# Will this change to a Trainium2 kernel pass its check?

The kernel runs 3 model parts in a row (pe, gru, lumina) on the 8 cores of one Trainium2 chip. It is written with Tile and Bass and kept as a source tree under src/, which a build step joins into one file. The check builds it, runs it in the instruction-level simulator with the race detector on, and compares the outputs with a reference. The source before the change passes.

## The change

~~~diff
--- a/src/pe/layer.py
+++ b/src/pe/layer.py
@@ -55,6 +55,7 @@
     attention.run(k, projected, s, after_maxes)
     read = mod.keep(k, k.mod)
     k.pe.after(k.dve, read)
+    k.x.departed(k.sp, k.x.sent)
     for key, out, in_ in down[4:]:
         k.stream.push(key, out, in_, [(k.pe, k.mod)])
     h2 = output.run(k, own[0].mark, lambda count: warm(k, banks.of("warm_wo"), count))
~~~

## Review

The diff adds a call of k.x.departed on k.sp with k.x.sent in src/pe/layer.py, between a wait of k.pe on k.dve and the pushes of down[4:]. Where is departed defined, where is sent advanced, and who else calls departed?

~~~text
$ grep -rnE 'departed|\.sent\b|arrived\(' src
src/pe/output.py:28:        k.x.arrived(k.pe, f"mix{j}")
src/pe/output.py:47:    k.x.arrived(k.pe, "mix2")
src/pe/layer.py:66:        k.x.departed(line, k.x.sent)
src/schedule.py:38:        k.x.arrived(k.pool, "nall")
src/schedule.py:49:        k.x.arrived(k.pool, "att1")
src/schedule.py:54:            out.arrived(k, k.sp)
src/schedule.py:55:        k.x.arrived(k.sp, "h2b")
src/schedule.py:62:        k.x.departed(k.pool, k.x.sent)
src/schedule.py:63:        y2[0].arrived(k, k.sp)
src/schedule.py:66:        y2[1].arrived(k, k.sp)
src/common/stream.py:11:            self.arrived(self.sp, i - most)
src/common/stream.py:24:            self.arrived(line, i)
src/common/stream.py:25:    def arrived(self, line, i):
src/common/results.py:13:    def arrived(self, k, line):
src/common/results.py:15:            k.x.arrived(line, key)
src/common/exchange.py:4:        self.left, self.sent = tc.alloc_semaphore("exchange_left"), 0
src/common/exchange.py:8:            self.arrived(*behind)
src/common/exchange.py:11:        self.sent += self.nc.gpsimd.remote_dma_broadcast_local_sem_inc
src/common/exchange.py:13:        return self.sent
src/common/exchange.py:18:    def arrived(self, line, key):
src/common/exchange.py:23:    def departed(self, line, sent):
src/lumina/reduce.py:9:    k.x.departed(line, k.send_free)
src/lumina/reduce.py:21:    k.x.arrived(k.pe, f"{key}{half}")
src/lumina/mlp.py:16:            k.x.arrived(k.pe, ("h2a", "h2b")[c // 6])
src/lumina/mlp.py:30:    k.send_free = k.x.sent
src/lumina/project.py:57:    k.x.arrived(k.pe, "nall")
src/lumina/mod.py:38:    k.x.arrived(k.dve, "mod")
~~~

The grep places departed at src/common/exchange.py:23 and the advance of sent at line 11; other callers are src/pe/layer.py:66, src/schedule.py:62 and src/lumina/reduce.py:9. On which semaphore and count does departed wait, and who must trigger the sends that are counted?

~~~text
$ cat -n src/common/exchange.py | sed -n '1,45p'
1	class Exchange:
2	    def __init__(self, tc, nc):
3	        self.tc, self.nc = tc, nc
4	        self.left, self.sent = tc.alloc_semaphore("exchange_left"), 0
5	        self.came = {}
6	    def send(self, key, dst, src, behind=None, **pattern):
7	        if behind:
8	            self.arrived(*behind)
9	        sem = self.tc.alloc_semaphore(f"came_{key}")
10	        self.nc.gpsimd.remote_dma_broadcast_einops(dst, src, sem, self.left, **pattern)
11	        self.sent += self.nc.gpsimd.remote_dma_broadcast_local_sem_inc
12	        self.came[key] = (sem, 16)
13	        return self.sent
14	    def gather(self, key, dst, src, behind=None):
15	        return self.send(key, dst, src, behind, repeat="R p f -> S p R f")
16	    def scatter(self, key, dst, src, behind=None):
17	        return self.send(key, dst, src, behind, rearrange="R p S f -> S p R f")
18	    def arrived(self, line, key):
19	        sem, value = self.came[key]
20	        if line.seen.get(key, 0) < value:
21	            line.e.wait_ge(sem, value)
22	            line.seen[key] = value
23	    def departed(self, line, sent):
24	        if line.seen.get("left", 0) < sent:
25	            line.e.wait_ge(self.left, sent)
26	            line.seen["left"] = sent
~~~

departed waits on the one shared semaphore exchange_left for the build-time total of sends, and skips the wait when line.seen already holds that total; sends go out on gpsimd. In src/pe/layer.py, what stands before and after the new line in build order?

~~~text
$ cat -n src/pe/layer.py | sed -n '1,80p'
1	from src.common import banks, consts, tables, vectors
2	from src.common.lines import Batch
3	from src.common.warm import warm
4	from src.gru import layer as gru_layer
5	from src.lumina import layer as lumina_layer
6	from src.lumina import load as lumina_load
7	from src.lumina import mod
8	from src.pe import attention, first, load, mlp, output, project
9	from src.pe.config import TILES
10	class Loads:
11	    def __init__(self, k):
12	        tc = k.tc
13	        self.early, self.late, self.consts, self.qkv = (Batch(tc, n) for n in ("early", "late", "consts", "qkv"))
14	        self.angles, self.own = Batch(tc, "angles"), Batch(tc, "own")
15	        self.x = [Batch(tc, f"x{t}") for t in range(TILES)]
16	def start(k):
17	    loads = Loads(k)
18	    load.x_and_weights(k, loads.x, loads.qkv)
19	    consts.load(k, loads.consts)
20	    tables.use(k, tables.GATES)
21	    vectors.load_early(k, loads.early)
22	    load.angles(k, loads.angles)
23	    vectors.load_late(k, loads.late)
24	    return loads
25	def run(k):
26	    nc, sb = k.nc, k.sb
27	    loads = start(k)
28	    loads.x[TILES - 1].done(k.sp)
29	    up, down = load.up_weights(k), load.down_weights(k)
30	    for key, out, in_ in (*load.output_weights(k), *up[:6]):
31	        k.stream.push(key, out, in_)
32	    projected, s = first.run(k, loads)
33	    k.pe.after(k.act, projected.tables)
34	    k.cols = vectors.turn(k, loads.late, project.BANK_SPARE)
35	    silu = mod.condition(k, (k.pool, k.cols))
36	    own = []
37	    def load_behind_projections():
38	        k.sp.after(k.pe, projected.last)
39	        k.sp.after(k.pe, projected.turns[2, 0].turned)
40	        k.sp.after(k.dve, projected.turns[2, 0].raw)
41	        k.pool.after(k.dve, projected.turns[2, 0].raw)
42	        k.sp.after(k.pool, k.pool.mark(nc.gpsimd.memset(sb.pe_xo[:, 1], 0.0)))
43	        load.own_rows(k, loads.own)
44	        for key, out, in_ in (*lumina_load.mod_weights(k), *up[6:], *down[:4]):
45	            k.stream.push(key, out, in_)
46	    projected.late[1] = load_behind_projections
47	    def after_maxes():
48	        own.append(output.Own(k, loads.own, s.max_ring.read[s.max_ring.count - 1]))
49	        def column(j):
50	            k.mod = mod.columns(k, silu, (j,))
51	        calls = [lambda j=j: column(j) for j in range(9)]
52	        for i, call in enumerate(own[0].calls()):
53	            calls.insert(2 * i, call)
54	        return calls
55	    attention.run(k, projected, s, after_maxes)
56	    read = mod.keep(k, k.mod)
57	    k.pe.after(k.dve, read)
58	    for key, out, in_ in down[4:]:
59	        k.stream.push(key, out, in_, [(k.pe, k.mod)])
60	    h2 = output.run(k, own[0].mark, lambda count: warm(k, banks.of("warm_wo"), count))
61	    tables.use(k, tables.GELU)
62	    mod.send(k, read, h2)
63	    act, x2_mark = mlp.up(k, h2)
64	    tables.use(k, tables.GATES)
65	    for line in (k.act, k.dve):
66	        k.x.departed(line, k.x.sent)
67	    gru_layer.prefetch(k, lumina_load.projection_weights(k))
68	    lumina_layer.prefetch_early(k)
69	    k.gains = mod.gains(k)
70	    entry = gru_layer.Entry(k, gru_layer.small_loads(k, [(k.pe, k.wo_done)]))
71	    angles = lumina_layer.Angles(k)
72	    return mlp.down(k, act, x2_mark, entry.chunk), entry, angles
~~~

The new line stands after attention.run (55) and before down[4:] (58), while mod.send and output.run come later; those lines do not show what k.sp carries later or which sends precede. In the attention.run that line 55 calls, which sends are issued, and on what do they wait?

~~~text
$ cat -n src/pe/attention.py | sed -n '36,112p'
36	            k.dve.after(*s.max_ring.read[s.max_ring.count - 1])
37	            marks.append(k.dve.mark(nc.vector.reduce_max(out=m, in_=sb.pe_m2[:, h, 0:tiles], axis=AXIS.X)))
38	    def finish():
39	        s.rows[job] = softmax.max_rows(k, m, marks[0], tiles, s.max_ring, sb.pe_qa[64:65, h, t0 : t0 + n], k.dve)
40	    return [lambda t=t: unit(t, 0) for t in range(tiles)], [lambda t=t: unit(t, 1) for t in range(tiles)], finish
41	def units_of(job):
42	    tiles = 512 // CHUNKS[job[0]][3]
43	    return [(job, t, tiles) for t in range(0, TILES, tiles)]
44	def score(k, s, job, t, tiles):
45	    sb, (j, h) = k.sb, job
46	    _, _, t0, n, _, _ = CHUNKS[j]
47	    probs = (sb.pe_PT0, sb.pe_PT1)[h]
48	    if t == 0:
49	        k.pe.after(k.dve, s.rows[job])
50	    free = (k.pe, s.weighed.get((j - 1, h, t + tiles - 1)))
51	    keys = [sb.pe_ka[:, h, u * P : (u + 1) * P] for u in range(t, t + tiles)]
52	    s.scored[job, t] = softmax.score_unit(k, s.score_ring, sb.pe_qa[:, h, t0 : t0 + n], keys, n, SCALE, probs[:, t : t + tiles, 0:n], free)
53	def value(k, s, job, t, tiles):
54	    sb, (j, h) = k.sb, job
55	    n = CHUNKS[j][3]
56	    probs = (sb.pe_PT0, sb.pe_PT1)[h]
57	    if t == 0:
58	        k.pe.after(k.dve, s.divided.get((j - 1, h)))
59	    for u in range(t, t + tiles):
60	        s.weighed[j, h, u] = softmax.value_unit(k, sb.bank(BANKS_OUT[h])[:, 0:n], sb.pe_va[:, u, h * P : h * P + P], probs[:, u, 0:n], s.scored[job, t], u == 0, u == TILES - 1)
61	def invert(k, s, job):
62	    sb, (j, h) = k.sb, job
63	    n = CHUNKS[j][3]
64	    mine, sums = softmax.halves(h == 1)
65	    k.act.after(k.pe, s.weighed[j, h, TILES - 1])
66	    k.act.after(k.dve, s.divided.get((j - 1, h)))
67	    k.act.chain(softmax.log(k, sb.pe_ln[mine, 0:n], sb.bank(BANKS_OUT[h])[sums, 0:n]))
68	    s.inverse[job] = k.act.mark(softmax.inverse(k, sb.pe_rl[mine, 0:n], sb.pe_ln[mine, 0:n]))
69	def divide(k, s, job):
70	    sb, (j, h) = k.sb, job
71	    _, _, _, n, each, own = CHUNKS[j]
72	    mine = softmax.halves(h == 1)[0]
73	    src = sb.bank(BANKS_OUT[h])[mine, 0:n].rearrange("p (c w) -> p c w", w=each)
74	    rec = sb.pe_rl[mine, 0:n].rearrange("p (c w) -> p c w", w=each)
75	    k.dve.after(k.act, s.inverse[job])
76	    s.divided[job] = k.dve.mark(k.nc.vector.tensor_mul(sb.pe_mix[mine, :, own : own + each], src, rec))
77	    if h == 1:
78	        k.pool.after(k.dve, s.divided[job])
79	        k.x.scatter(f"mix{j}", sb.pe_mixall[:, :, own : own + each], sb.pe_mix[:, :, own : own + each])
80	def begin(k, p, n):
81	    for which in range(2):
82	        p.turns[0, which].hold(k.pe)
83	    k.pe.after(k.pool, p.blank)
84	    k.pe.after(k.act, n.copied[TILES - 1])
85	    return State(k)
86	def run(k, p, s, after_maxes):
87	    for i in (1, 2):
88	        p.turns[i, 1].hold(k.pe)
89	    for which in range(2):
90	        k.pe.after(k.act, p.raw[2, which])
91	    k.pe.after(*s.early_ring.read[s.early_ring.count - 1])
92	    tables.use(k, tables.ATTENTION)
93	    maxes = s.maxes
94	    units = [unit for job in JOBS for unit in units_of(job)]
95	    later, last = {}, []
96	    for call in p.beside:
97	        maxes.pop(0)()
98	        call()
99	    beside = len(maxes)
100	    for i in range(len(units) + 2 + LATER[-1]):
101	        if i < len(units):
102	            score(k, s, *units[i])
103	        if i in p.late:
104	            p.late[i]()
105	        while maxes and len(maxes) > beside - (i + 1) * beside / (len(units) - SPARE):
106	            maxes.pop(0)()
107	            if not maxes:
108	                last = after_maxes()
109	        if last:
110	            last.pop(0)()
111	        if 2 <= i < len(units) + 2:
112	            job, t, tiles = units[i - 2]
~~~

divide sends each mix chunk at src/pe/attention.py:79 after k.pool waits on DVE (78). Hazards: mod.send, later in layer.py, may raise exchange_left before k.sp's wait is met; k.sp may block loads the sends need. In src/lumina/mod.py, is the mod send tied to k.sp or to an arrival?

~~~text
$ cat -n src/lumina/mod.py | sed -n '1,60p'
1	from src.common import banks, vectors
2	from src.common.names import ACT, P
3	from src.lumina.config import GAIN_A, GAIN_M, KC, SHIFT_A
4	BANK = banks.of("mod")
5	def vector(k, which, c=0, count=1):
6	    at = KC * which + c
7	    return k.sb.l_mod[:, :, :].rearrange("p r j -> p (r j)")[:, at : at + count]
8	def condition(k, cols):
9	    nc, sb = k.nc, k.sb
10	    cond = vectors.col(k, "lumina_cond", 0, KC)
11	    k.act.after(*cols)
12	    k.pool.after(*cols)
13	    k.pool.after(k.act, k.act.mark(nc.scalar.activation(out=sb.l_th[:, :], in_=cond, func=ACT.Tanh, scale=0.5)))
14	    k.pool.chain(nc.gpsimd.tensor_mul(sb.l_c0[:, :], sb.l_th[:, :], cond))
15	    k.pool.chain(nc.gpsimd.tensor_add(sb.l_c0[:, :], sb.l_c0[:, :], cond))
16	    return k.pool.mark(nc.gpsimd.tensor_scalar_mul(sb.l_silu[:, :], sb.l_c0[:, :], 0.5))
17	def chunk(k, j, silu):
18	    nc, sb = k.nc, k.sb
19	    k.pe.after(k.pool, silu)
20	    for i in range(3):
21	        k.stream.wait(k.pe, f"l_mod{i}")
22	    for c in range(KC):
23	        inst = nc.tensor.matmul(sb.bank(BANK)[:, j : j + 1], lhsT=sb.l_w_mod[:, c, j * P : (j + 1) * P], rhs=sb.l_silu[:, c : c + 1], start=(c == 0), stop=(c == KC - 1))
24	    return inst
25	def columns(k, silu, blocks):
26	    for j in blocks:
27	        inst = chunk(k, j, silu)
28	    return k.pe.mark(inst)
29	def keep(k, mark):
30	    k.dve.after(k.pe, mark)
31	    return k.dve.mark(k.nc.vector.tensor_add(k.sb.l_modown[:, :], k.sb.bank(BANK)[:, 0:9], vectors.col(k, "lumina_b_mod", 0, 9)))
32	def send(k, read, past):
33	    for line, m in (*past, (k.dve, read)):
34	        k.pool.after(line, m)
35	    k.x.gather("mod", k.sb.l_mod[:, :, :], k.sb.l_modown[:, :])
36	def gains(k):
37	    nc, sb = k.nc, k.sb
38	    k.x.arrived(k.dve, "mod")
39	    nc.vector.tensor_copy(sb.l_sh[:, :], vector(k, SHIFT_A, 0, KC))
40	    nc.vector.tensor_scalar_add(sb.l_g1[:, :], vector(k, GAIN_A, 0, KC), 1.0)
41	    return k.dve.mark(nc.vector.tensor_scalar_add(sb.l_g2[:, :], vector(k, GAIN_M, 0, KC), 1.0))
~~~

mod.send, lines 32 to 35, passes no behind, and k.pool waits for the marks of past and for DVE's read. layer.py line 62 passes h2, from output.run. In src/pe/output.py, on what does h2 rest, and does any of it depend on k.sp after its new wait?

~~~text
$ cat -n src/pe/output.py | sed -n '1,80p'
1	from src.common import banks, consts, norm, vectors
2	from src.common.names import ALU, P
3	from src.pe.config import EPS, KC, OWN, WIDTH
4	BANKS, BANK_B, BANKS_OWN, BANKS_NORM, BANKS_NORM_B = (banks.of(name) for name in ("wo", "wo_b", "own", "norm", "norm_b"))
5	A, B = slice(0, P), slice(P, OWN)
6	class Own:
7	    def __init__(self, k, batch, free):
8	        self.k = k
9	        batch.done(k.pe)
10	        k.pe.after(*free)
11	    def calls(self):
12	        return [lambda i=i: self.quarter(i) for i in range(4)]
13	    def quarter(self, i):
14	        k, nc, sb, half = self.k, self.k.nc, self.k.sb, i // 2
15	        ps = sb.bank_bf(BANKS_OWN[half])[:, 0 : 4 * OWN].rearrange("p (k t) -> p k t", k=4)
16	        for c in (2 * i, 2 * i + 1):
17	            nc.tensor.transpose(ps[:, c % 4, 0:P], sb.pe_xo[:, 0, c * P : (c + 1) * P], sb.k_ident[:, :])
18	            inst = nc.tensor.transpose(ps[:, c % 4, P:OWN], sb.pe_xo[:, 1, c * P : (c + 1) * P], sb.k_ident[:, 0:32])
19	        if i % 2:
20	            k.dve.after(k.pe, k.pe.mark(inst))
21	            k.dve.after(k.pool, k.cols)
22	            rows = slice(4 * half, 4 * half + 4)
23	            bias = sb.v_bols[:, rows].unsqueeze(2).broadcast_to([P, 4, OWN])
24	            self.mark = k.dve.mark(nc.vector.tensor_tensor(out=sb.pe_x2e[:, rows], in0=ps, in1=bias, op=ALU.add))
25	def first_tokens(k, x_mark):
26	    nc, sb = k.nc, k.sb
27	    for j in range(2):
28	        k.x.arrived(k.pe, f"mix{j}")
29	    for i in range(2):
30	        k.stream.wait(k.pe, f"w_o{i}")
31	    k.pe.after(k.dve, x_mark)
32	    k.dve.after(k.dve, x_mark)
33	    read, parts = {}, []
34	    for m in range(KC):
35	        ps = sb.bank(BANKS[m % 4])[:, 0:P]
36	        k.pe.after(k.dve, read.get(m - 4))
37	        for r in range(KC):
38	            inst = nc.tensor.matmul(ps, lhsT=sb.w_o[:, r, m * P : (m + 1) * P], rhs=sb.pe_mixall[:, r, A], start=(r == 0), stop=(r == KC - 1))
39	        k.dve.after(k.pe, k.pe.mark(inst))
40	        x = sb.pe_x2e[:, m, A]
41	        read[m] = k.dve.mark(nc.vector.scalar_tensor_tensor(out=x, in0=ps, scalar=vectors.col(k, "pe_ls_a", m), in1=x, op0=ALU.mult, op1=ALU.add))
42	        k.act.after(k.dve, read[m])
43	        parts.append((sb.pe_x2b[:, m, A], k.act, k.act.mark(nc.scalar.copy(sb.pe_x2b[:, m, A], x))))
44	    return read[KC - 1], parts
45	def last_tokens(k):
46	    nc, sb = k.nc, k.sb
47	    k.x.arrived(k.pe, "mix2")
48	    n = OWN - P
49	    ps = sb.bank(BANK_B)[:, 0 : KC * n].rearrange("p (m t) -> p m t", t=n)
50	    for m in range(KC):
51	        for r in range(KC):
52	            w = sb.w_o[:, r, m * P : (m + 1) * P]
53	            inst = nc.tensor.matmul(ps[:, m], lhsT=w, rhs=sb.pe_mixall[:, r, B], start=m + r == 0, stop=r == KC - 1, skip_group_check=True)
54	    k.wo_done = k.pe.mark(inst)
55	    k.dve.after(k.pe, k.wo_done)
56	    x, t, scale = sb.pe_x2e[:, :, B], sb.pe_cb[:, :, :], vectors.col(k, "pe_ls_a", 0, KC).unsqueeze(2).broadcast_to([P, KC, n])
57	    k.dve.chain(nc.vector.tensor_mul(t, ps, scale))
58	    mark = k.dve.mark(nc.vector.tensor_add(x, t, x))
59	    k.act.after(k.dve, mark)
60	    return mark, (k.act, k.act.mark(nc.scalar.copy(sb.pe_x2b[:, :, B], x)))
61	def run(k, x_mark, warm):
62	    sb, eps = k.sb, consts.eps(k, EPS)
63	    mark, parts = first_tokens(k, x_mark)
64	    (last_mark, rounded), ready = last_tokens(k), []
65	    first = norm.feature_norm(
66	        k, sb.pe_x2e[:, :, A], mark, parts, sb.pe_c[:, :, :], sb.pe_sq[:, :, A], sb.pe_rstd[:, 1, A], sb.pe_rstd[:, 0, A], KC, P, WIDTH,
67	        eps, BANKS_NORM, sb.pe_h2[:, :, A], lambda i: vectors.col(k, "pe_g_m", i), lambda i: vectors.col(k, "pe_b_m", i),
68	    )
69	    next(first)
70	    last = norm.short_norm(
71	        k, last_mark, sb.pe_x2e[:, :, B], sb.pe_x2b[:, :, B], rounded, sb.pe_cb[:, :, :], sb.pe_sq[:, :, B], sb.pe_rstd[:, 1, B], sb.pe_rstd[:, 0, B], KC, OWN - P,
72	        WIDTH, eps, BANKS_NORM_B, sb.pe_h2[:, :, B], vectors.col(k, "pe_g_m", 0, KC), vectors.col(k, "pe_b_m", 0, KC), lambda i, m: ready.append((k.dve, m)),
73	    )
74	    next(last)
75	    next(first)
76	    warm(3)
77	    next(last)
78	    warm(5)
79	    marks = norm.finish(first)
80	    norm.finish(last)
~~~

h2 rests on last_tokens, where k.pe waits for arrival of mix2 (line 47); lines 1 to 80 show no wait on exchange_left and none for a load of down[4:]. The first grep placed k.stream's waits in src/common/stream.py. Does push issue at once on k.sp, or can a load the output needs land behind the new wait?

~~~text
$ cat -n src/common/stream.py | sed -n '1,45p'
1	LANES = 6
2	class Stream:
3	    def __init__(self, tc, sp):
4	        self.sp = sp
5	        self.sems = [tc.alloc_semaphore(f"stream_{i}") for i in range(LANES)]
6	        self.count = 0
7	        self.at = {}
8	    def push(self, key, out, in_, free=(), most=LANES):
9	        i, lane = self.count, self.count % LANES
10	        if i >= most:
11	            self.arrived(self.sp, i - most)
12	        for line, mark in free:
13	            self.sp.after(line, mark)
14	        self.sp.e.dma_start(out=out, in_=in_).then_inc(self.sems[lane], 16)
15	        self.at[key] = i
16	        self.count += 1
17	    def pieces(self, key, parts, free=(), most=LANES):
18	        for i, (out, in_) in enumerate(parts):
19	            self.push((key, i), out, in_, free, most)
20	        self.at[key] = self.count - 1, len(parts)
21	    def wait(self, line, key):
22	        last, count = self.at[key] if isinstance(self.at[key], tuple) else (self.at[key], 1)
23	        for i in range(max(last - count + 1, last - LANES + 1), last + 1):
24	            self.arrived(line, i)
25	    def arrived(self, line, i):
26	        lane, value = i % LANES, 16 * (i // LANES + 1)
27	        name = f"stream_{lane}"
28	        if line.seen.get(name, 0) < value:
29	            line.e.wait_ge(self.sems[lane], value)
30	            line.seen[name] = value
~~~

push issues its dma_start at once on k.sp (line 14), after the loads of earlier pushes, so no earlier load moves behind the new wait. Open: whether the mod send's increment can meet that wait early. What do the pages in docs say of unordered increments, remote sends and semaphore races?

~~~text
$ grep -rnE '[Ss]emaphore race|different increments|unordered increment|local_sem|remote_dma' docs
(library or docs, not printed)
~~~

The docs grep pointed to docs/trainium-docs/collectives.md:319 and engines/05-dma-engines.md, where the send is said to run on SDMA engines, not on iDMA; no rule on early increments showed in the matching lines. Which library lines deal with how sends from one core complete, in order or not, and with semaphore races?

~~~text
$ grep -rnE 'semaphore race|SemaphoreRace|sem_race|local_sem.*(order|race|wait)|sends?.*(complete|finish|land).*order|def remote_dma_broadcast_einops' lib/concourse
(library or docs, not printed)
~~~

That grep pointed to lib/concourse/bass.py:811 and to race_detector.pyi:42, where a SemaphoreRace class exists. In the send in bass.py, what order of completion between two sends on one core is promised?

~~~text
$ cat -n lib/concourse/bass.py | sed -n '809,876p'
(library or docs, not printed)
~~~

The wrapper in bass.py only forwards local_sem and states no completion order; it hands over to lib/concourse/bass_core_rust.pyi, at line 284. Does the race detector's stub, lib/concourse/race_detector.pyi, which defines SemaphoreRace at line 42, say which increments it counts as able to meet a wait?

~~~text
$ grep -rnE '[Ss]emaphore|increment|wait|order' lib/concourse/race_detector.pyi
(library or docs, not printed)
~~~

Lines 133 to 139 of the stub describe one call, for a DMA whose increment has not landed and for its ring positions; the matching lines state no rule for two sends. The earlier grep pointed to bass_core_rust.pyi:284, where bass.py forwards. Does the text there say whether completions of two sends from one core raise local_sem in issue order?

~~~text
$ cat -n lib/concourse/bass_core_rust.pyi | sed -n '280,355p'
(library or docs, not printed)
~~~

The stub gives signatures, no completion order, so whether sends raise exchange_left in issue order stays open and is weighed as unguarded. No line read orders mod.send behind k.sp's new wait. Does the check report that the mod send's increment can meet this wait?

## Verdict

1. The change makes k.sp wait on exchange_left for k.x.sent, before down[4:] is pushed (src/pe/layer.py:55-59).
2. exchange_left is one shared semaphore: each send raises it (src/common/exchange.py:10-11), and departed asks only for a total (23-26). At the new line that total includes the mix sends of src/pe/attention.py:79; mod.send comes later, at layer.py:62.
3. Before the change, layer.py:66 asked ACT and DVE for the total after mod.send, so the mod increment was part of the count awaited there.
4. Now k.sp waits for a total without mod. mod.send makes k.pool wait for h2's marks and DVE's read (src/lumina/mod.py:32-35), with no behind. h2 rests on PE's wait for arrival of mix2 (src/pe/output.py:47), which is a came_ semaphore and says nothing of k.sp. The lines read show no dependence of output.run on down[4:]. So the mod increment is not ordered after k.sp's wait, and could stand in for a mix increment that is still due.
5. Deadlock: push issues at once (src/common/stream.py:14), so earlier loads stay ahead of the wait, and the mix sends precede it in build order; a cycle is unlikely.
6. Memory: the change moves no tile and removes no wait.
7. Open: completion order of sends was not found in the library lines. The heaviest risk, step 4, likely comes out as a semaphore race.

Forecast: semaphore race.

## The check

~~~text
tile_stack_pe_gru_lumina.py: 47 modules, 2147 lines
E   concourse.bass_interp.WorkerRaceCondition: Worker process crashed during simulation: 1 (exit code 1), 2 (exit code 1), 3 (exit code 1), 4 (exit code 1), 5 (exit code 1), 6 (exit code 1), 7 (exit code 1), 8 (exit code 1)
E   Worker 1 raised bass_rust.SemaphoreRace: Pool (I-1892) increments semaphore 112 from 48 to 64 and is not ordered after SP (I-1608)'s wait for it >= 48, which can be met by Pool (I-1221) (incremented it to 16), Pool (I-1467) (incremented it to 32), Pool (I-1602) (incremented it to 48) and also by Pool (I-1467) (incremented it to 32), Pool (I-1602) (incremented it to 48) and this update: on hardware the wait may pass after either.
E   (The other workers' errors are in this exception's `raised`, and on stderr.)
1 failed
~~~

## Finding the cause

The check names a SemaphoreRace: Pool I-1892 raises semaphore 112 from 48 to 64 unordered after SP I-1608's wait for 48. To order the send behind that wait, a mark on k.sp or a load behind it could serve. Where are Line and its after, mark and chain defined?

~~~text
$ grep -rnE 'class |def (after|mark|chain|done|hold|__init__)|sp\.mark|pool\.mark' src/common
src/common/arena.py:16:class Arena:
src/common/arena.py:17:    def __init__(self, nc, rows):
src/common/lines.py:1:class Line:
src/common/lines.py:2:    def __init__(self, tc, engine, name):
src/common/lines.py:7:    def mark(self, inst):
src/common/lines.py:11:    def chain(self, inst):
src/common/lines.py:15:    def after(self, line, value):
src/common/lines.py:19:class Batch:
src/common/lines.py:20:    def __init__(self, tc, name):
src/common/lines.py:26:    def done(self, line):
src/common/stream.py:2:class Stream:
src/common/stream.py:3:    def __init__(self, tc, sp):
src/common/results.py:2:class Rows:
src/common/results.py:3:    def __init__(self, k, name, rows, width):
src/common/rope.py:2:class Tables:
src/common/rope.py:3:    def __init__(self, wide, bank):
src/common/rope.py:12:            spread = k.pool.mark(nc.gpsimd.tensor_copy(self.wide[:, 4 * i : 4 * i + n, h], src))
src/common/rope.py:29:class Turn:
src/common/rope.py:30:    def __init__(self, raw, turned, read):
src/common/rope.py:32:    def hold(self, line):
src/common/exchange.py:1:class Exchange:
src/common/exchange.py:2:    def __init__(self, tc, nc):
src/common/softmax.py:2:class Pass:
src/common/softmax.py:3:    def __init__(self, banks):
~~~

The check puts the race between a Pool increment, likely that of the mod send, and the wait on k.sp. The change should keep the early departed on k.sp. Where do pe_mix and the down weights stand in src?

~~~text
$ grep -rnE 'pe_mix\b|w_down|down_weights|k\.stream\.wait' src
src/main.py:32:        "lumina_w_gate": by_column, "lumina_w_up": by_column, "lumina_w_down": by_row,
src/pe/output.py:30:        k.stream.wait(k.pe, f"w_o{i}")
src/pe/layer.py:29:    up, down = load.up_weights(k), load.down_weights(k)
src/pe/mlp.py:15:            k.stream.wait(k.pe, f"w_up{j // 4}")
src/pe/mlp.py:38:                    k.stream.wait(k.pe, f"w_dn{j // 4}")
src/pe/plan.py:33:    ("pe_mix", A0 + 24768, (P, 8, 160), BF, "att", "wo"),
src/pe/attention.py:76:    s.divided[job] = k.dve.mark(k.nc.vector.tensor_mul(sb.pe_mix[mine, :, own : own + each], src, rec))
src/pe/attention.py:79:        k.x.scatter(f"mix{j}", sb.pe_mixall[:, :, own : own + each], sb.pe_mix[:, :, own : own + each])
src/pe/load.py:26:def down_weights(k):
src/pe/load.py:27:    src = k.ins["pe_w_down"][:, :].rearrange("(j p) n -> p j n", p=128)
src/gru/output.py:18:            k.stream.wait(k.pe, f"g_w_o{i}")
src/gru/steps.py:38:        k.stream.wait(k.pe, f"g_w_back{i}")
src/gru/steps.py:66:        k.stream.wait(k.pe, f"g_w_in{i}")
src/lumina/output.py:13:        k.stream.wait(k.pe, f"l_w_o{i}")
src/lumina/mlp.py:11:        k.stream.wait(k.pe, key)
src/lumina/mlp.py:32:    k.stream.wait(k.pe, "l_down")
src/lumina/mlp.py:40:            inst = nc.tensor.matmul(ps, lhsT=sb.l_w_down[:, j, m * P : (m + 1) * P], rhs=sb.l_hid[:, j], start=(j == 0), stop=(j == HC - 1))
src/lumina/plan.py:12:    ("l_w_down", W0 + 72192, (P, 4, 1536), BF, "gru", "l_down"),
src/lumina/plan.py:73:    "k_mats", "l_mod", "l_recv", "l_x2", "l_h2all", "l_w_gate", "l_w_up", "l_w_down", "l_sg", "l_hid", "l_send", "l_c2", "l_y", "l_yn",
src/lumina/mod.py:21:        k.stream.wait(k.pe, f"l_mod{i}")
src/lumina/fold.py:13:            self.k.stream.wait(line, f"l_qkv{i}")
src/lumina/load.py:19:    src = rows(k, "lumina_w_down")
src/lumina/load.py:20:    out.append(("l_down", [(sb.l_w_down[:, c, at : at + 512], src[:, c, at : at + 512]) for c in range(src.shape[1]) for at in range(0, 1536, 512)]))
~~~

Line.mark, chain and after stand in src/common/lines.py, lines 7, 11 and 15; pe_mix lies at A0 + 24768 for the phases att to wo, by src/pe/plan.py:33. What does a mark in lines.py need, and does after wait on a count that a k.sp mark could carry?

~~~text
$ cat -n src/common/lines.py | sed -n '1,40p'
1	class Line:
2	    def __init__(self, tc, engine, name):
3	        self.e, self.name = engine, name
4	        self.sem = tc.alloc_semaphore(f"line_{name}")
5	        self.n = 0
6	        self.seen = {}
7	    def mark(self, inst):
8	        inst.then_inc(self.sem, 1)
9	        self.n += 1
10	        return self.n
11	    def chain(self, inst):
12	        value = self.mark(inst)
13	        self.after(self, value)
14	        return value
15	    def after(self, line, value):
16	        if value and self.seen.get(line.name, 0) < value:
17	            self.e.wait_ge(line.sem, value)
18	            self.seen[line.name] = value
19	class Batch:
20	    def __init__(self, tc, name):
21	        self.name, self.sem, self.n = name, tc.alloc_semaphore(f"batch_{name}"), 0
22	    def load(self, engine, out, in_):
23	        engine.dma_start(out=out, in_=in_).then_inc(self.sem, 16)
24	        self.n += 16
25	        return self
26	    def done(self, line):
27	        if line.seen.get(self.name, 0) < self.n:
28	            line.e.wait_ge(self.sem, self.n)
29	            line.seen[self.name] = self.n
~~~

A mark needs an instruction that takes then_inc, and after waits on line.sem, so a k.sp mark would serve, if SP has an instruction to carry it. In src/pe/plan.py, where pe_mix stands at line 33, do down weights share its bytes, so that the new wait guards an overlay there?

~~~text
$ cat -n src/pe/plan.py | sed -n '1,70p'
1	from src.common.names import BF, F32, P
2	W_QKV, W_O, W_UP, W_DN, A0 = 4096, 10240, 26624, 92160, 157696
3	X_TILES = W_DN + 45056
4	DN_HEAD = 16
5	ROWS = (
6	    ("w_qkv", W_QKV, (P, 3, 8, P), BF, "start", "qkv"),
7	    ("w_o", W_O, (P, 8, 1024), BF, "start", "wo"),
8	    ("w_up", W_UP, (P, 8, 8, 512), BF, "start", "up"),
9	    ("w_dn", W_DN, (P, DN_HEAD, 1024), BF, "start", "down"),
10	    ("w_dn_tail", W_DN + DN_HEAD * 2048, (P, 32 - DN_HEAD, 1024), BF, "up", "down"),
11	    ("pe_x", X_TILES, (P, 10, 1024), BF, "start", "qkv"),
12	    ("pe_hT", A0, (P, 8, 1280), BF, "start", "qkv"),
13	    ("pe_hn", W_DN + 32768, (P, 4, 1024), BF, "start", "qkv"),
14	    ("pe_qb", A0 + 20736, (P, 2, 2, 512), BF, "start", "qkv"),
15	    ("pe_t1", A0 + 26624, (P, 2, 512), BF, "start", "qkv"),
16	    ("pe_t2", W_DN + 40960, (P, 2, 512), BF, "start", "qkv"),
17	    ("pe_cvb", A0 + 28672, (P, P), F32, "start", "qkv"),
18	    ("pe_qa", A0 + 29184, (P, 2, 1280), BF, "start", "att"),
19	    ("pe_ka", A0 + 34304, (P, 2, 1280), BF, "start", "att"),
20	    ("pe_va", A0 + 39424, (P, 10, 256), BF, "start", "att"),
21	    ("pe_cosT", A0 + 44544, (P, 1280), BF, "start", "qkv"),
22	    ("pe_sinT", A0 + 47104, (P, 1280), BF, "start", "qkv"),
23	    ("pe_mixall", A0 + 49664, (P, 8, 160), BF, "start", "wo"),
24	    ("v_bqkv", A0 + 53504, (1, 3, P), BF, "start", "qkv"),
25	    ("pe_angn", A0 + 52224, (P, 2, 10, 32), BF, "start", "qkv"),
26	    ("pe_angx", W_DN + 43008, (P, 8, 2, 32, 2), BF, "start", "qkv"),
27	    ("pe_PT0", A0, (P, 10, 512), BF, "att", "att"),
28	    ("pe_PT1", A0 + 10240, (P, 10, 512), BF, "att", "att"),
29	    ("pe_m2", A0 + 20480, (P, 2, 4, 2), F32, "att", "att"),
30	    ("pe_m1", A0 + 20608, (P, 2, 4), BF, "att", "att"),
31	    ("pe_ln", A0 + 20672, (P, 512), F32, "att", "att"),
32	    ("pe_rl", A0 + 22720, (P, 512), F32, "att", "att"),
33	    ("pe_mix", A0 + 24768, (P, 8, 160), BF, "att", "wo"),
34	    ("pe_xo", A0 + 44544, (P, 2, 1024), BF, "att", "att"),
35	    ("pe_x2e", W_QKV, (P, 8, 160), F32, "att", "up"),
36	    ("pe_x2", A0, (P, 8, 160), F32, "up", "down"),
37	    ("pe_x2b", A0 + 5120, (P, 8, 160), BF, "wo", "wo"),
38	    ("pe_c", A0 + 7680, (P, 8, 128), F32, "wo", "wo"),
39	    ("pe_cb", A0 + 11776, (P, 8, 32), F32, "wo", "wo"),
40	    ("pe_sq", A0 + 12800, (P, 8, 160), BF, "wo", "wo"),
41	    ("pe_h2", A0 + 15360, (P, 8, 160), BF, "wo", "up"),
42	    ("pe_rstd", A0 + 17920, (P, 2, 160), F32, "wo", "wo"),
43	    ("pe_hid", A0 + 29184, (P, 32, 160), BF, "up", "down"),
44	    ("pe_y0", A0 + 19200, (P, 8, 160), BF, "down", "l_att"),
45	    ("pe_y0n", A0 + 21760, (P, 2, 1024), BF, "down", "l_qkv"),
46	)
~~~

In plan.py pe_mix spans phases att to wo, and no down-weight row overlaps it; w_dn_tail starts at phase up. A wait of k.pool on a down[4:] load would order the mod send behind SP's wait. In src/pe/load.py, where the grep placed down_weights at line 26, what keys do its entries carry?

~~~text
$ cat -n src/pe/load.py | sed -n '1,40p'
1	from concourse import bass
2	from src.pe.config import TILES
3	from src.pe.plan import DN_HEAD
4	def x_and_weights(k, tiles, weights):
5	    names = iter(enumerate(("pe_w_q", "pe_w_k", "pe_w_v")))
6	    for t in range(TILES):
7	        tiles[t].load(k.nc.sync, k.sb.pe_x[:, t], k.ins["pe_x"][t * 128 : (t + 1) * 128, :])
8	        if t in (1, 2, 3):
9	            i, name = next(names)
10	            weights.load(k.nc.sync, k.sb.w_qkv[:, i], k.ins[name][:, :].rearrange("(p k) n -> p k n", k=8))
11	def angles(k, batch):
12	    for i, name in enumerate(("pe_cos", "pe_sin")):
13	        batch.load(k.nc.sync, k.sb.pe_angn[:, i], k.ins[name][:, :].rearrange("(t p) d -> p t d", p=128))
14	def own_rows(k, batch):
15	    nc, sb = k.nc, k.sb
16	    x = k.ins["pe_x"][:, :].rearrange("(i c b) d -> c i b d", c=8, b=16)
17	    mine = x[bass.ds(k.pid, 1)]
18	    batch.load(nc.sync, sb.pe_xo[:, 0], mine[0:1, 0:8].squeeze(0))
19	    batch.load(nc.sync, sb.pe_xo[0:32, 1], mine[0:1, 8:10].squeeze(0))
20	def output_weights(k):
21	    src = k.ins["pe_w_o"][:, :].rearrange("(k p) n -> p k n", p=128)
22	    return [(f"w_o{i}", k.sb.w_o[:, 4 * i : 4 * i + 4], src[:, 4 * i : 4 * i + 4]) for i in range(2)]
23	def up_weights(k):
24	    src = k.ins["pe_w_up"][:, :].rearrange("(k p) (g n) -> p g k n", p=128, n=512)
25	    return [(f"w_up{g}", k.sb.w_up[:, g], src[:, g]) for g in range(8)]
26	def down_weights(k):
27	    src = k.ins["pe_w_down"][:, :].rearrange("(j p) n -> p j n", p=128)
28	    head = DN_HEAD // 4
29	    out = [(f"w_dn{g}", k.sb.w_dn[:, 4 * g : 4 * g + 4], src[:, 4 * g : 4 * g + 4]) for g in range(head)]
30	    for g in range(head, 8):
31	        at = 4 * g - DN_HEAD
32	        out.append((f"w_dn{g}", k.sb.w_dn_tail[:, at : at + 4], src[:, 4 * g : 4 * g + 4]))
33	    return out
~~~

The entries pushed from down[4:] carry keys w_dn4 to w_dn7 (src/pe/load.py:28-32), so stream.wait can name w_dn4. SP issues that load only after its wait on exchange_left. Does holding k.pool for the arrival of w_dn4 ahead of mod.send order the mod increment behind SP's wait?

The message names a Pool increment of semaphore 112 from 48 to 64, and SP's wait for 48. Three earlier Pool updates reach 16, 32 and 48. By the lines read these are likely the mix sends of src/pe/attention.py:79, and the last is likely mod.send of src/lumina/mod.py:35. The new line 58 of src/pe/layer.py asks k.sp for the total of three sends on exchange_left. mod.send waits for h2's marks and DVE's read, and its increment is not ordered after that wait. The updates of the second and third sends plus the mod update also make 48, so SP could pass with the first send still in flight. A load that SP issues after the wait, once awaited by k.pool ahead of mod.send, gives the missing order.

~~~diff
--- a/src/pe/layer.py
+++ b/src/pe/layer.py
@@ -60,6 +60,7 @@
         k.stream.push(key, out, in_, [(k.pe, k.mod)])
     h2 = output.run(k, own[0].mark, lambda count: warm(k, banks.of("warm_wo"), count))
     tables.use(k, tables.GELU)
+    k.stream.wait(k.pool, "w_dn4")
     mod.send(k, read, h2)
     act, x2_mark = mlp.up(k, h2)
     tables.use(k, tables.GATES)
~~~

The check likely passes: SP's wait for 48 precedes the load of w_dn4, k.pool waits for that load, and the mod send follows on Pool, so its increment comes after SP's wait. The added wait likely closes no cycle, since the pushes of down[4:] depend on earlier work.

~~~text
tile_stack_pe_gru_lumina.py: 47 modules, 2148 lines
Relative error of output 0 in the simulator: 2.944e-03
Relative error of output 1 in the simulator: 4.073e-03
Relative error of output 2 in the simulator: 4.555e-03
1 passed
~~~

## Why

In src/pe/layer.py the change makes k.sp wait until exchange_left reaches the running total of the sends so far, 48 in the message. In src/common/exchange.py every send raises that one semaphore. mod.send makes k.pool wait for h2's marks and DVE's read, and none of these follows SP's wait. The check reported a SemaphoreRace: Pool's increment from 48 to 64 was not ordered after that wait, which the second and third updates plus this one could also meet. With k.pool waiting, ahead of mod.send, for w_dn4, which SP loads after its wait, the check passed; this bears out the missing order.

In these runs, SP's wait for a partial total of exchange_left failed while the next send was unordered after it, and held once that send waited for a load issued behind the wait.

Read before the verdict: src/common/exchange.py:1-45, src/pe/layer.py:1-80, src/pe/attention.py:36-112, src/lumina/mod.py:1-60, src/pe/output.py:1-80, src/common/stream.py:1-45, lib/concourse/bass.py:809-876, lib/concourse/bass_core_rust.pyi:280-355.
